# Will this change to a Trainium2 kernel pass its check?

The kernel runs 3 model parts in a row (wan, longf, mobilellm) on the 8 cores of one Trainium2 chip. It is written with Tile and Bass and kept as a source tree under src/, which a build step joins into one file. The check builds it, runs it in the instruction-level simulator with the race detector on, and compares the outputs with a reference. The source before the change passes.

## The change

~~~diff
--- a/src/common/arena.py
+++ b/src/common/arena.py
@@ -2,24 +2,31 @@
 ARENA_BYTES = 206 * 1024
 RING_SLOTS, SLOT_BYTES = 18, 6144
 PAD = 64
+FAR = 5
 def round_up(n):
     return (n + PAD - 1) // PAD * PAD
 def plan(rows, stages, base):
     at = {s: i for i, s in enumerate(stages)}
-    todo = sorted(rows, key=lambda r: (at[r[3]] - at[r[4]], -nbytes(r[1], r[2])))
+    size_of = lambda r: round_up(nbytes(r[1], r[2]))
+    life = lambda r: at[r[4]] - at[r[3]] + 1
+    todo = sorted(rows, key=lambda r: (life(r) < len(stages), -life(r) * size_of(r), r[0]))
     placed, out = [], {}
     for name, shape, dtype, first, last in todo:
         lo, hi, size = at[first], at[last], round_up(nbytes(shape, dtype))
         assert lo <= hi and name not in out, name
-        taken = sorted((o, o + s) for o, s, a, b in placed if a <= hi and b >= lo)
-        offset = 0
-        for a, b in taken:
-            if a - offset >= size:
-                break
-            offset = max(offset, b)
-        assert offset + size <= base, f"{name}: {offset + size} bytes at {first}..{last}, of {base}"
-        placed.append((offset, size, lo, hi))
-        out[name] = (offset, shape, dtype)
+        best = None
+        for offset in sorted({0, *(o + s for o, s, _, _ in placed), *(o - size for o, _, _, _ in placed)}):
+            if offset < 0 or offset + size > base:
+                continue
+            gap = FAR
+            for o, s, a, b in placed:
+                if o < offset + size and offset < o + s:
+                    gap = min(gap, a - hi if a > hi else lo - b)
+            if gap > 0 and (best is None or gap > best[0]):
+                best = (gap, offset)
+        assert best, f"{name}: no {size} bytes at {first}..{last}"
+        placed.append((best[1], size, lo, hi))
+        out[name] = (best[1], shape, dtype)
     return out
 class Arena:
     def __init__(self, ctx, nc, rows, stages):
--- a/src/common/base.py
+++ b/src/common/base.py
@@ -16,7 +16,7 @@
 class Kit:
     def __init__(self, tc, ins, outs):
         self.tc, self.nc, self.ins, self.outs = tc, tc.nc, ins, outs
-        self.sb, self.stream, self.ranks = None, None, None
+        self.sb, self.stream, self.turn = None, None, 0
     def bank(self, b):
         return self.ps[b // 2][:, (b % 2) * 512:(b % 2) * 512 + 512]
     def pair(self, p):
--- a/src/common/exchange.py
+++ b/src/common/exchange.py
@@ -1,21 +1,24 @@
 from concourse.libnrt import CoreAddress
 from concourse.replica_groups import get_dma_mask_from_physical, get_hbm_peer, logical_to_physical_core_id
 from src.common.base import CORES, GROUPS, POOL, SP
+STREAMS = 3
+def broadcast(kit, dst, src, **word):
+    kit.turn += 1
+    with kit.tc.collective(replica_groups=GROUPS, shared_outs=[dst], sems=1, stream=f"chip{kit.turn % STREAMS}") as cc:
+        inc = cc.remote_dma_broadcast_einops(dst, src, remote_sem=cc.sems[0], **word)
+        cc.wait_inc(cc.sems[0], inc, acquire=[dst])
 def gather(kit, dst, src, pattern):
-    with kit.tc.collective(replica_groups=GROUPS, shared_outs=[dst], sems=1) as cc:
-        inc = cc.remote_dma_broadcast_einops(dst, src, remote_sem=cc.sems[0], repeat=pattern)
-        cc.wait_inc(cc.sems[0], inc, acquire=[dst])
+    broadcast(kit, dst, src, repeat=pattern)
 def scatter(kit, dst, src, pattern):
-    with kit.tc.collective(replica_groups=GROUPS, shared_outs=[dst], sems=1) as cc:
-        inc = cc.remote_dma_broadcast_einops(dst, src, remote_sem=cc.sems[0], rearrange=pattern)
-        cc.wait_inc(cc.sems[0], inc, acquire=[dst])
+    broadcast(kit, dst, src, rearrange=pattern)
 def swap(kit, pairs):
-    with kit.tc.collective(replica_groups=GROUPS, shared_outs=[dst for dst, _ in pairs], sems=1, alternate_barrier_sems=True) as cc:
+    outs = [dst for dst, _ in pairs]
+    with kit.tc.collective(replica_groups=GROUPS, shared_outs=outs, sems=1, alternate_barrier_sems=True, stream="pair") as cc:
         for arm in kit.tc.SwitchCoreId([POOL], n=128):
             peer = get_hbm_peer(arm.pa)
             for dst, src in pairs:
                 cc.remote_dma(dst, src, remote_sem=cc.sems[0], pid=peer.peer_pid, routing_id=peer.peer_routing_id, dma_engine_mask=peer.peer_dma_mask)
-        cc.wait_inc(cc.sems[0], 16 * len(pairs), acquire=[dst for dst, _ in pairs])
+        cc.wait_inc(cc.sems[0], 16 * len(pairs), acquire=outs)
 def to_rank0(arm):
     zero = logical_to_physical_core_id(arm.logical - arm.logical % CORES, arm.node_id_4)
     where = CoreAddress.from_physical(zero)
@@ -23,16 +26,15 @@
 def arrivals_at_rank0():
     masks = [get_dma_mask_from_physical(logical_to_physical_core_id(r, 0), logical_to_physical_core_id(0, 0)) for r in range(1, CORES)]
     return sum(bin(m).count("1") for m in masks)
-def collect(kit, pairs):
-    outs = [every for every, _ in pairs]
-    with kit.tc.collective(replica_groups=GROUPS, shared_outs=outs, sems=1, alternate_barrier_sems=True) as cc:
+def collect(kit, whole, parts):
+    with kit.tc.collective(replica_groups=GROUPS, shared_outs=[whole], sems=1, alternate_barrier_sems=True, stream="rank0") as cc:
         for arm in kit.tc.SwitchCoreId([POOL], n=128):
             me = arm.logical % CORES
-            for every, own in pairs if me else ():
-                cc.remote_dma(every[:, me], own, remote_sem=cc.sems[0], **to_rank0(arm))
+            for dst, src in parts(me) if me else ():
+                cc.remote_dma(dst, src, remote_sem=cc.sems[0], **to_rank0(arm))
             if not me:
                 cc.wait_entry_barrier(synchronizes=[])
-                cc.wait_inc(cc.sems[0], arrivals_at_rank0() * len(pairs), acquire=outs)
+                cc.wait_inc(cc.sems[0], arrivals_at_rank0() * len(parts(1)), acquire=[whole])
 def on_rank0(kit, body):
     for arm in kit.tc.SwitchCoreId([SP], n=128):
         if arm.logical % CORES == 0:
--- a/src/longf/config.py
+++ b/src/longf/config.py
@@ -15,7 +15,7 @@
     ("l_stat", [128, 32], F32, "l_qkv", "m_o"), ("l_mix", [128, T], BF, "l_attn", "l_o"), ("l_mix_all", [128, 8, OWN], BF, "l_attn", "l_o"),
     ("l_z", [OWN, D], F32, "l_o", "l_down"), ("l_x1", [OWN, D], F32, "l_o", "l_down"), ("l_x1b", [OWN, D], BF, "l_o", "l_o"),
     ("l_x1t", [128, KT, OWN], BF, "l_o", "l_up"), ("l_hid", [128, HT, OWN], BF, "l_up", "l_down"),
-    ("y1", [OWN, D], BF, "l_down", "m_o"), ("y1_all", [OWN, 8, D], BF, "l_down", "m_o"), ("l_sq", [OWN, D], BF, "l_down", "l_down"),
+    ("y1", [OWN, D], BF, "l_down", "m_o"), ("l_sq", [OWN, D], BF, "l_down", "l_down"),
 ]
 def loads(kit):
     ins, pid, out = kit.ins, kit.pid_sp, []
--- a/src/longf/rows.py
+++ b/src/longf/rows.py
@@ -106,8 +106,6 @@
         s.finish(dve, sb["y1"], sb["l_z"], sb["l_x1"], sb["l_gm"], sb["l_bm"], sb["l_stat"], sb["m_y"], kit.ps[0])
         s.finish(act, sb["l_sq"], sb["eps5"], sb["eps6"], sb["y1"])
         s.finish(pe, sb["l_hid"], sb["ident"], sb["ones_sq"], sb["l_brow"], sb["m_y"])
-def store(engine, kit):
-    out = kit.outs[1][:, :].rearrange("(r u) d -> u r d", u=OWN)
-    engine.dma_start(out=out[:, 1:8, :], in_=kit.sb["y1_all"][:, 1:8, :])
-    engine.dma_start(out=out[:, 0, :], in_=kit.sb["y1"][:])
+def rows_of(whole, y1, r):
+    return [(whole[OWN * r:OWN * (r + 1), :], y1[:])]
 
--- a/src/schedule.py
+++ b/src/schedule.py
@@ -8,7 +8,7 @@
 from src.longf import attention as l_attention, config as longf, enter as l_enter, rows as l_rows
 from src.mobilellm import attention as m_attention, config as mobilellm, enter as m_enter, rows as m_rows
 from src.wan import attention as w_attention, bias as w_bias, config as wan, cross, cross_output, ffn, memkv, mod, norm, output, qkv, query
-from src.wan.tokens import own, store_all
+from src.wan.tokens import own, rows_of
 FIRST, LAST = wan.STAGES[0], mobilellm.STAGES[-1]
 GROUPS_OF_LOADS = ("load_a", "load_x0", "load_x1", "load_b", "load_c", "load_d", "load_e", "load_f", "load_g", "load_h")
 def join_loads(first, second, third):
@@ -38,7 +38,6 @@
     consts.build(kit)
     mod.first(kit)
     nc.scalar.preload_act_table_set(EXP_SET)
-    memkv.keys(kit)
     norm.run(kit)
     norm.rope_tables(kit)
     qkv.keys(kit)
@@ -66,31 +65,39 @@
     nc, sb = kit.nc, kit.sb
     nc.scalar.preload_act_table_set(EXP_SET)
     l_attention.project(kit)
-    collect(kit, [(sb[f"y0_all_{h}"][:], sb[f"y0_{h}"][:]) for h in ("lo", "hi")])
+    halves = [sb["y0_lo"], sb["y0_hi"]]
+    y0 = nc.dram_tensor("y0_whole", list(kit.outs[0].shape), wan.BF)
+    collect(kit, y0[:, :], lambda r: rows_of(y0, halves, r))
     l_attention.attend(kit)
     with section(kit, "mobilellm loads") as s:
         m_enter.load(kit, s, nc.scalar)
     l_rows.output(kit)
-    on_rank0(kit, lambda engine: store_all(engine, kit.outs[0], [(sb[f"y0_all_{h}"], sb[f"y0_{h}"]) for h in ("lo", "hi")]))
+    store_whole(kit, 0, y0, rows_of(y0, halves, 0))
     m_enter.tables(kit)
     l_rows.up(kit)
     m_enter.fold_attention(kit)
     l_rows.down(kit)
     m_enter.spread(kit)
+    m_enter.fold_hidden(kit)
 def mobilellm_layer(kit):
     nc, sb = kit.nc, kit.sb
     nc.scalar.preload_act_table_set(EXP_SET)
-    collect(kit, [(sb["y1_all"][:], sb["y1"][:])])
     m_attention.project(kit)
-    m_enter.fold_hidden(kit)
+    y1 = nc.dram_tensor("y1_whole", list(kit.outs[1].shape), wan.BF)
+    collect(kit, y1[:, :], lambda r: l_rows.rows_of(y1, sb["y1"], r))
     m_attention.attend(kit)
-    on_rank0(kit, lambda engine: l_rows.store(engine, kit))
     m_rows.output(kit)
+    store_whole(kit, 1, y1, l_rows.rows_of(y1, sb["y1"], 0))
     m_rows.up(kit)
     m_rows.down(kit)
     m_rows.total(kit)
-    collect(kit, [(sb["y2_all"][:], sb["y2"][:])])
+    every = sb["y2_all"]
+    collect(kit, every[:], lambda r: [(every[:, r, :], sb["y2"][:])])
     on_rank0(kit, lambda engine: m_rows.store(engine, kit))
+def store_whole(kit, i, whole, own_rows):
+    for dst, src in own_rows:
+        kit.nc.sync.dma_start(out=dst, in_=src)
+    on_rank0(kit, lambda engine: engine.dma_start(out=kit.outs[i][:, :], in_=whole[:, :]))
 def run(tc, ins, outs):
     kit = Kit(tc, ins, outs)
     nc = kit.nc
--- a/src/wan/config.py
+++ b/src/wan/config.py
@@ -13,7 +13,7 @@
     **{f"wan_w_{n}": (None, GROUPED) for n in ("q", "k", "v", "ck", "cv")},
     **{f"wan_{n}": (GROUPED,) for n in ("b_q", "b_k", "b_v", "b_ck", "b_cv", "g_qn", "g_kn", "g_ckn")},
 }
-STAGES = ["w_mod", "w_mem", "w_ln", "w_qkv", "w_attn", "w_mix", "w_o", "w_cq", "w_cross", "w_co", "w_up", "w_down", "w_out"]
+STAGES = ["w_mod", "w_ln", "w_qkv", "w_attn", "w_mix", "w_o", "w_cq", "w_cross", "w_co", "w_up", "w_down", "w_out"]
 BUFFERS = [
     ("cond_rows", [12, 128], BF, "w_mod", "w_mod"), ("cond", [128, 12], BF, "w_mod", "w_attn"),
     ("vec_rows", [90, 128], BF, "w_mod", "w_mod"), ("vecs", [128, 90], F32, "w_mod", "w_up"),
@@ -21,18 +21,18 @@
     ("late", [128, 10], F32, "w_qkv", "w_qkv"), ("late_row", [10, 128], F32, "w_qkv", "w_attn"), ("late_rows", [80, 128], F32, "w_qkv", "w_mix"),
     ("gate_rows", [12, 2, 128], BF, "w_mix", "w_o"),
     ("mod", [128, 72], F32, "w_mod", "w_co"),
-    ("mem", [128, D], BF, "w_mod", "w_mem"), ("mem_t", [128, KT, 128], BF, "w_mem", "w_qkv"),
-    ("mk", [128, G], BF, "w_mem", "w_qkv"), ("memkv", [128, 6, 128], BF, "w_qkv", "w_attn"),
+    ("mem", [128, D], BF, "w_mod", "w_ln"), ("mem_t", [128, KT, 128], BF, "w_ln", "w_qkv"),
+    ("mk", [128, G], BF, "w_ln", "w_qkv"), ("memkv", [128, 6, 128], BF, "w_qkv", "w_attn"),
     ("memkv_all", [128, 8, 6, 128], BF, "w_qkv", "w_cross"),
     ("brow", [128, D], BF, "w_qkv", "w_down"), ("brow_g", [128, 768], BF, "w_mod", "w_qkv"),
-    ("g_q", [128, G], BF, "w_mod", "w_qkv"), ("g_k", [128, G], BF, "w_mod", "w_qkv"), ("g_ck", [128, G], BF, "w_mod", "w_mem"),
+    ("g_q", [128, G], BF, "w_mod", "w_qkv"), ("g_k", [128, G], BF, "w_mod", "w_qkv"), ("g_ck", [128, G], BF, "w_mod", "w_ln"),
     ("g_cq", [128, D], BF, "w_qkv", "w_cq"),
     ("x_half", [128, TILES, D], BF, "w_mod", "w_ln"), ("ln_stat", [128, 84], F32, "w_ln", "w_ln"), ("h_t", [128, KT, 512], BF, "w_ln", "w_qkv"),
     ("cos", [128, TILES, 64], BF, "w_mod", "w_ln"), ("sin", [128, TILES, 64], BF, "w_mod", "w_ln"),
     ("cos2", [128, TILES, 64, 2], BF, "w_ln", "w_qkv"), ("sin2", [128, TILES, 64, 2], BF, "w_ln", "w_qkv"),
     ("raw", [128, 2, TILES, G], BF, "w_qkv", "w_qkv"), ("rope_a", [128, 2, G], BF, "w_qkv", "w_qkv"), ("rope_b", [128, 2, G], BF, "w_qkv", "w_qkv"),
-    ("rot", [128, 2, TILES, G], BF, "w_qkv", "w_qkv"), ("square", [128, 512], BF, "w_mem", "w_cq"),
-    ("ssq", [128, 5], F32, "w_mem", "w_qkv"), ("sum_row", [5, 128], F32, "w_qkv", "w_qkv"), ("sum_rows", [40, 128], F32, "w_qkv", "w_qkv"),
+    ("rot", [128, 2, TILES, G], BF, "w_qkv", "w_qkv"), ("square", [128, 512], BF, "w_ln", "w_cq"),
+    ("ssq", [128, 5], F32, "w_ln", "w_qkv"), ("sum_row", [5, 128], F32, "w_qkv", "w_qkv"), ("sum_rows", [40, 128], F32, "w_qkv", "w_qkv"),
     ("rstd", [128, 5], F32, "w_qkv", "w_qkv"), ("rstd_q", [128, 4], F32, "w_attn", "w_attn"), ("stat", [128, 64], F32, "w_cross", "w_co"),
     ("diag4", [128, 4, 128], BF, "w_qkv", "w_cross"), ("diag_m", [128, 128], BF, "w_qkv", "w_qkv"),
     ("k_own", [128, HEADS, 512], BF, "w_qkv", "w_attn"), ("k_oth", [128, HEADS, 512], BF, "w_qkv", "w_attn"),
@@ -49,7 +49,7 @@
     ("x2_h", [128, D], BF, "w_co", "w_co"), ("h2", [128, KT, 128], BF, "w_co", "w_up"), ("h2_oth", [128, KT, 128], BF, "w_co", "w_up"),
     ("hid", [128, HT, 256], BF, "w_up", "w_down"), ("x2g", [128, HALF], F32, "w_down", "w_down"),
     *((f"part{i}{o}", [128, HALF], BF, "w_down", "w_down") for i in range(2) for o in ("", "_oth")),
-    *((f"y0_{h}", [128, HALF], BF, "w_down", "l_o") for h in ("lo", "hi")), *((f"y0_all_{h}", [128, 8, HALF], BF, "w_down", "l_o") for h in ("lo", "hi")),
+    *((f"y0_{h}", [128, HALF], BF, "w_down", "l_o") for h in ("lo", "hi")),
 ]
 def loads(kit):
     ins, pid, out = kit.ins, kit.pid_sp, []
--- a/src/wan/memkv.py
+++ b/src/wan/memkv.py
@@ -1,6 +1,5 @@
 from src.common.base import ACT, ALU
 from src.common.exchange import gather
-from src.common.lines import section
 from src.wan import config as C
 from src.wan.bias import bias_row
 def project(kit, s, name, psum):
@@ -11,27 +10,29 @@
             last = kit.nc.tensor.matmul(psum, lhsT=kit.sb["mem_t"][:, 6 * i + k, :], rhs=w[:, k, :], start=False, stop=i == 1 and k == 5)
         s.pe.did(last)
         s.drop(f"w_{name}{i}")
-def keys(kit):
+def turn_memory(kit, s):
     nc, sb = kit.nc, kit.sb
-    with section(kit, "wan memory keys") as s:
-        for q in range(3):
-            p = kit.bank16(q)
-            for j in range(4):
-                k = 4 * q + j
-                last = nc.tensor.transpose(p[:, j * 128:(j + 1) * 128], sb["mem"][:, k * 128:(k + 1) * 128], sb["ident"][:])
-            s.pe.did(last)
-            s.act.after(s.pe)
-            s.act.did(nc.scalar.activation(sb["mem_t"][:, 4 * q:4 * q + 4, :], p[:, 0:512].rearrange("p (a b) -> p a b", a=4), ACT.Copy))
-        s.pe.after(s.act)
-        p = kit.bank(3)[:, 0:C.G]
-        project(kit, s, "ck", p)
-        s.act.after(s.pe)
-        s.act.did(nc.scalar.activation(sb["square"][:, 0:C.G], p, ACT.Square, accum_out=sb["ssq"][:, 4:5]))
-        s.dve.after(s.act)
-        s.dve.did(nc.vector.tensor_tensor(out=sb["mk"][:], in0=p, in1=sb["g_ck"][:], op=ALU.mult))
-        s.finish(s.pe, sb["mem"], sb["mem_t"], sb["ident"], sb["ones_sq"], sb["brow_g"])
-        s.finish(s.act, sb["square"], sb["ssq"], kit.ps[0])
-        s.finish(s.dve, sb["mk"], sb["g_ck"], kit.ps[1])
+    for q in range(3):
+        p = kit.bank16(4 + q)
+        for j in range(4):
+            k = 4 * q + j
+            last = nc.tensor.transpose(p[:, j * 128:(j + 1) * 128], sb["mem"][:, k * 128:(k + 1) * 128], sb["ident"][:])
+        s.act.after(s.pe, s.pe.did(last))
+        s.act.did(nc.scalar.activation(sb["mem_t"][:, 4 * q:4 * q + 4, :], p[:, 0:512].rearrange("p (a b) -> p a b", a=4), ACT.Copy))
+    s.finish(s.pe, sb["mem"])
+    s.finish(s.act, kit.ps[2], kit.ps[3], sb["mem_t"])
+def keys(kit, s, psum):
+    nc, sb = kit.nc, kit.sb
+    s.pe.after(s.act)
+    project(kit, s, "ck", psum)
+    s.act.after(s.pe)
+    n = s.act.did(nc.scalar.activation(sb["square"][:, 0:C.G], psum, ACT.Square, accum_out=sb["ssq"][:, 4:5]))
+    s.finish(s.act, sb["square"], sb["ssq"])
+    def gain():
+        s.dve.after(s.act, n)
+        s.dve.did(nc.vector.tensor_tensor(out=sb["mk"][:], in0=psum, in1=sb["g_ck"][:], op=ALU.mult))
+        s.finish(s.dve, sb["mk"], sb["g_ck"], kit.ps[3])
+    return gain
 def values(kit, s, psum):
     project(kit, s, "cv", psum)
     s.act.after(s.pe)
--- a/src/wan/norm.py
+++ b/src/wan/norm.py
@@ -1,7 +1,7 @@
 from src.common.base import ACT, ALU
 from src.common.lines import section
 from src.common.norms import moments, normalize, rsqrt, stats
-from src.wan import config as C
+from src.wan import config as C, memkv
 from src.wan.mod import apply_first
 from src.wan.tokens import half
 def load(kit, s, piece):
@@ -48,8 +48,10 @@
         measure(0)
         a0 = act.n
         measure(1)
+        a1 = act.n
+        memkv.turn_memory(kit, s)
         divide(0, a0)
-        divide(1, act.n)
+        divide(1, a1)
         ready = apply_first(kit, s, kit.bank(4)[:, 0:24])
         act.after(dve, ready)
         pe.after(dve, normal[1])
@@ -63,8 +65,10 @@
                 turn(0, k + 4)
             if k == 5:
                 measure(3)
+                a3 = act.n
+        gain = memkv.keys(kit, s, kit.bank(7)[:, 0:C.G])
         divide(2, a2)
-        divide(3, act.n)
+        divide(3, a3)
         pe.after(dve, normal[3])
         for k in range(C.KT):
             turn(1, k)
@@ -72,7 +76,8 @@
                 modulate(1, k - 3)
         for k in range(C.KT - 3, C.KT):
             modulate(1, k)
-        s.finish(pe, sb["x_half"], sb["ident"], sb["ident_f"], sb["mod_a_rows"])
+        gain()
+        s.finish(pe, sb["x_half"], sb["ident"], sb["ident_f"], sb["mod_a_rows"], sb["ones_sq"], sb["brow_g"], sb["mem_t"])
         s.finish(dve, sb["h_t"], sb["mod"], sb["vecs"], kit.ps[0], kit.ps[1], kit.ps[2])
         s.finish(act, sb["h_t"], sb["ln_stat"], sb["eps6"], kit.ps[1], kit.ps[0])
 def rope_tables(kit):
--- a/src/wan/tokens.py
+++ b/src/wan/tokens.py
@@ -14,13 +14,13 @@
         (dst[64 * t + at:64 * t + at + n, :], src[ds(pid * (2 * n) + lo + n * t, n), :])
         for at, n, lo, _ in PARTS for t in range(2)
     ]
-def store_all(engine, dst, halves):
-    for at, n, lo, hi in PARTS:
-        view = dst[lo:hi, :].rearrange("(r a j) d -> a j r d", a=2, j=n)
+def rows_of(whole, halves, r):
+    out = []
+    for at, n, lo, _ in PARTS:
         for t in range(2):
-            rows = slice(64 * t + at, 64 * t + at + n)
-            for half, (every, own) in enumerate(halves):
-                cols = slice(half * every.shape[2], (half + 1) * every.shape[2])
-                engine.dma_start(out=view[t, :, 1:8, cols], in_=every[rows, 1:8, :])
-                engine.dma_start(out=view[t, :, 0, cols], in_=own[rows, :])
+            first = lo + 2 * n * r + n * t
+            for i, half in enumerate(halves):
+                cols = slice(i * half.shape[1], (i + 1) * half.shape[1])
+                out.append((whole[first:first + n, cols], half[64 * t + at:64 * t + at + n, :]))
+    return out
 
~~~

## Review

The diff moves the memory-key work from its own section into norm.run, on kit.bank16(4 + q) and kit.bank(7), and hands mem_t, ssq and square to new finish calls. The question is which engine writes and reads which bank and tile in norm.run, and in what order, so that the inserted turn_memory and keys can be placed among them.

~~~text
$ cat -n src/wan/norm.py | sed -n '1,80p'
1	from src.common.base import ACT, ALU
2	from src.common.lines import section
3	from src.common.norms import moments, normalize, rsqrt, stats
4	from src.wan import config as C
5	from src.wan.mod import apply_first
6	from src.wan.tokens import half
7	def load(kit, s, piece):
8	    x = kit.sb["x_half"]
9	    s.load(f"load_x{piece}", x, half(x, kit.ins["wan_x"], kit.pid_act % 2, slice(2 * piece, 2 * piece + 2)), kit.nc.scalar)
10	def load_rope(kit, s):
11	    for name in ("cos", "sin"):
12	        s.load("load_d", kit.sb[name], half(kit.sb[name], kit.ins[f"wan_{name}"], kit.pid_sp % 2))
13	def run(kit):
14	    nc, sb = kit.nc, kit.sb
15	    with section(kit, "wan first norm") as s:
16	        pe, dve, act = s.pe, s.dve, s.act
17	        st = [sb["ln_stat"][:, 21 * i:21 * i + 21] for i in range(C.TILES)]
18	        normal, turned, emptied = {}, {}, {}
19	        def measure(i):
20	            for c in range(3):
21	                stats(s, sb["x_half"][:, i, :], st[i], c, 3)
22	            moments(s, st[i], 3)
23	            act.after(dve)
24	            rsqrt(s, st[i][:, 20:21], st[i][:, 19:20], "eps6")
25	        def divide(i, n):
26	            dve.after(act, n)
27	            x = sb["x_half"][:, i, :]
28	            normal[i] = normalize(s, x, x, st[i][:, 18:19], st[i][:, 20:21])
29	        def turn(b, k):
30	            j = 12 * b + k
31	            p = kit.bank16(j % 4)[:, 0:256]
32	            if j >= 4:
33	                pe.after(*emptied[j - 4])
34	            for a in range(2):
35	                i = 2 * b + a
36	                last = nc.tensor.transpose(p[:, a * 128:(a + 1) * 128], sb["x_half"][:, i, k * 128:(k + 1) * 128], sb["ident"][:])
37	            turned[j] = pe.did(last)
38	        def modulate(b, k):
39	            j = 12 * b + k
40	            p, out = kit.bank16(j % 4)[:, 0:256], sb["h_t"][:, k, 256 * b:256 * b + 256]
41	            scale, shift = sb["mod"][:, 12 + k:13 + k], sb["mod"][:, k:k + 1]
42	            if k % 2:
43	                dve.after(pe, turned[j])
44	                emptied[j] = (dve, dve.did(nc.vector.tensor_scalar(out=out, in0=p, scalar1=scale, scalar2=shift, op0=ALU.mult, op1=ALU.add)))
45	            else:
46	                act.after(pe, turned[j])
47	                emptied[j] = (act, act.did(nc.scalar.activation(out, p, ACT.Identity, scale=scale, bias=shift)))
48	        measure(0)
49	        a0 = act.n
50	        measure(1)
51	        divide(0, a0)
52	        divide(1, act.n)
53	        ready = apply_first(kit, s, kit.bank(4)[:, 0:24])
54	        act.after(dve, ready)
55	        pe.after(dve, normal[1])
56	        for k in range(4):
57	            turn(0, k)
58	        measure(2)
59	        a2 = act.n
60	        for k in range(C.KT):
61	            modulate(0, k)
62	            if k + 4 < C.KT:
63	                turn(0, k + 4)
64	            if k == 5:
65	                measure(3)
66	        divide(2, a2)
67	        divide(3, act.n)
68	        pe.after(dve, normal[3])
69	        for k in range(C.KT):
70	            turn(1, k)
71	            if k >= 3:
72	                modulate(1, k - 3)
73	        for k in range(C.KT - 3, C.KT):
74	            modulate(1, k)
75	        s.finish(pe, sb["x_half"], sb["ident"], sb["ident_f"], sb["mod_a_rows"])
76	        s.finish(dve, sb["h_t"], sb["mod"], sb["vecs"], kit.ps[0], kit.ps[1], kit.ps[2])
77	        s.finish(act, sb["h_t"], sb["ln_stat"], sb["eps6"], kit.ps[1], kit.ps[0])
78	def rope_tables(kit):
79	    nc, sb = kit.nc, kit.sb
80	    with section(kit, "wan rotary tables") as s:
~~~

norm.run lines 48 to 56 show measure(0), measure(1), divide, then apply_first on kit.bank(4)[:, 0:24]; the diff puts turn_memory, which writes kit.bank16(4 + q), ahead of it, so bank 4 would serve both. From the import at line 5 the question is which engine writes bank 4 in apply_first and what it waits for first.

~~~text
$ cat -n src/wan/mod.py | sed -n '1,75p'
1	from src.common.base import ACT, ALU, BF
2	from src.common.exchange import gather
3	from src.common.lines import section
4	from src.wan import config as C
5	def load(kit, s):
6	    sb, ins, act = kit.sb, kit.ins, kit.nc.scalar
7	    s.load("load_a", sb["cond_rows"], [(sb["cond_rows"][:], ins["wan_cond"][:, :].rearrange("o (a b) -> (o a) b", b=128))], act)
8	    rows, blocks = sb["vec_rows"], lambda x: x.rearrange("(a b) -> a b", b=128)
9	    s.load("load_a", rows, [
10	        (rows[0:72, :], blocks(ins["wan_b_mod"][:])), (rows[72:89, :], blocks(ins["wan_b_up"][0:2176])),
11	        (rows[89:90, :], blocks(ins["wan_b_up"][2112:2240])),
12	    ], act)
13	def columns(kit, s, names, per, blocks, psum):
14	    views = [s.weights(n) for n in names]
15	    for b in range(blocks):
16	        for k in range(C.KT):
17	            w = views[k // per][:, k % per, b * 128:(b + 1) * 128]
18	            last = kit.nc.tensor.matmul(psum[:, b:b + 1], lhsT=w, rhs=kit.sb["cond"][:, k:k + 1], start=k == 0, stop=k == C.KT - 1)
19	    s.pe.did(last)
20	    for n in names:
21	        s.drop(n)
22	def first(kit):
23	    nc, sb = kit.nc, kit.sb
24	    with section(kit, "wan modulation a") as s:
25	        pe, dve, act = s.pe, s.dve, s.act
26	        cond, vecs, cols, rows = kit.bank16(7)[:, 0:12], kit.bank16(6)[:, 0:90], kit.bank(5)[:, 0:3], kit.bank(4)[0:3, 0:128]
27	        pe.did(nc.tensor.transpose(cond, sb["cond_rows"][:, :], sb["ident"][0:12, 0:12]))
28	        act.after(pe)
29	        act.did(nc.scalar.activation(sb["cond"][:], cond, ACT.Silu))
30	        pe.did(nc.tensor.transpose(vecs, sb["vec_rows"][:, :], sb["ident"][0:90, 0:90]))
31	        dve.after(pe)
32	        dve.did(nc.vector.tensor_copy(sb["vecs"][:], vecs))
33	        s.finish(dve, sb["vecs"])
34	        pe.after(act)
35	        columns(kit, s, ["w_mod_a0", "w_mod_a1"], 6, 3, cols)
36	        dve.after(pe)
37	        dve.did(nc.vector.tensor_copy(sb["mod_a"][:], cols))
38	        pe.after(dve)
39	        pe.did(nc.tensor.transpose(rows, sb["mod_a"][:], sb["ident_f"][:]))
40	        dve.after(pe)
41	        dve.did(nc.vector.tensor_copy(sb["mod_a_row"][:], rows))
42	        s.finish(dve, sb["mod_a"], sb["mod_a_row"], kit.ps[3], kit.ps[2])
43	        s.finish(pe, sb["cond_rows"], sb["vec_rows"], sb["cond"], sb["ident"], sb["ident_f"])
44	    gather(kit, sb["mod_a_rows"][:], sb["mod_a_row"][:], "R p f -> S (R p) f")
45	def apply_first(kit, s, psum):
46	    nc, sb = kit.nc, kit.sb
47	    s.pe.did(nc.tensor.transpose(psum, sb["mod_a_rows"][:], sb["ident_f"][0:24, 0:24]))
48	    s.dve.after(s.pe)
49	    s.dve.did(nc.vector.tensor_tensor(out=sb["mod"][:, 0:24], in0=psum, in1=sb["vecs"][:, 0:24], op=ALU.add))
50	    s.dve.after(s.dve)
51	    return s.dve.did(nc.vector.tensor_scalar(out=sb["mod"][:, 12:24], in0=sb["mod"][:, 12:24], scalar1=1.0, scalar2=None, op0=ALU.add))
52	def second(kit, s, psum):
53	    columns(kit, s, ["w_mod_b0", "w_mod_b1", "w_mod_b2"], 4, 6, psum)
54	    s.dve.after(s.pe)
55	    return s.dve.did(kit.nc.vector.tensor_copy(kit.sb["late"][:, 4:10], psum))
56	def spread(kit):
57	    nc, sb = kit.nc, kit.sb
58	    with section(kit, "wan modulation spread") as s:
59	        pe, dve = s.pe, s.dve
60	        psum = kit.bank(7)[:, 0:80]
61	        pe.did(nc.tensor.transpose(psum, sb["late_rows"][:], sb["ident_f"][0:80, 0:80]))
62	        dve.after(pe)
63	        by_core = lambda x, n: x.rearrange("p (r b) -> p r b", b=n)
64	        dve.did(nc.vector.tensor_tensor(out=by_core(sb["mod"][:, 24:72], 6), in0=by_core(psum, 10)[:, :, 4:10], in1=by_core(sb["vecs"][:, 24:72], 6), op=ALU.add))
65	        pe.after(dve)
66	        for a, at in enumerate((24, 60)):
67	            p = kit.bank(6 - a)[0:12, 0:128]
68	            pe.did(nc.tensor.transpose(p, sb["mod"][:, at:at + 12], sb["ident_f"][:]))
69	            dve.after(pe)
70	            dve.did(nc.vector.tensor_copy(sb["gate_rows"][:, a, :], p))
71	        dve.did(nc.vector.tensor_scalar(out=sb["mod"][:, 48:60], in0=sb["mod"][:, 48:60], scalar1=1.0, scalar2=None, op0=ALU.add))
72	        s.finish(dve, sb["mod"], sb["gate_rows"], sb["vecs"], kit.ps[2], kit.ps[3])
73	        s.finish(pe, sb["ident_f"], sb["late_rows"])
74	    line = nc.dram_tensor("wan_gates", [2, C.D], BF)
75	    nc.scalar.dma_start(out=line[:, :].rearrange("a (b f) -> b a f", f=128), in_=sb["gate_rows"][:])
~~~

Line 47 of src/wan/mod.py answers: the tensor engine transposes into that bank with no wait stated, while turn_memory has the scalar engine read bank 4; the same tile mod_a_rows comes from the gather at line 44. Hazards so far: bank 4 overwritten early, ps[2] and ps[3] finished twice, arena overlap, stream barriers, DRAM stores. The question is what section, after, did and finish order.

~~~text
$ cat -n src/common/lines.py | sed -n '1,80p'
1	from contextlib import contextmanager
2	class Line:
3	    def __init__(self, engine, sem):
4	        self.engine, self.sem, self.n = engine, sem, 0
5	    def did(self, inst, by=1):
6	        inst.then_inc(self.sem, by)
7	        self.n += by
8	        return self.n
9	    def after(self, line, n=None):
10	        self.engine.wait_ge(line.sem, line.n if n is None else n)
11	class Section:
12	    def __init__(self, kit):
13	        nc, sem = kit.nc, kit.sems
14	        self.kit, self.done, self.loaded, self.read, self.groups = kit, {}, {}, {}, {}
15	        self.pe, self.dve, self.act = Line(nc.tensor, sem["pe"]), Line(nc.vector, sem["dve"]), Line(nc.scalar, sem["act"])
16	        self.pool, self.sp = Line(nc.gpsimd, sem["pool"]), Line(nc.sync, sem["sp"])
17	    def finish(self, line, *tensors, n=None):
18	        self.done.setdefault((line.sem, line.n if n is None else n), []).extend(t[:] for t in tensors)
19	    def load(self, group, tensor, parts, engine=None):
20	        engine = engine or self.kit.nc.sync
21	        sem = self.kit.sems[group]
22	        entry = self.groups.setdefault(group, [sem, 0, []])
23	        for dst, src in parts:
24	            engine.dma_start(out=dst, in_=src).then_inc(sem, 16)
25	            entry[1] += 16
26	        entry[2].append(tensor)
27	    def weights(self, name, line=None):
28	        stream = self.kit.stream
29	        slot = stream.slot(name)
30	        if slot in self.loaded:
31	            (line or self.pe).engine.wait_ge(stream.sems[slot], self.loaded[slot])
32	        return stream.get(name)
33	    def drop(self, name, line=None, n=None):
34	        stream, line = self.kit.stream, line or self.pe
35	        n = line.n if n is None else n
36	        slot = stream.slot(name)
37	        self.read[slot] = (line, n)
38	        self.sp.after(line, n)
39	        count = stream.release_into(name, self.loaded.get(slot, 0))
40	        if count:
41	            self.loaded[slot] = count
42	    def prefetch(self, count):
43	        stream = self.kit.stream
44	        for _ in range(count):
45	            slot, n = stream.start_into()
46	            self.loaded[slot] = n
47	    def keep(self, *names):
48	        stream = self.kit.stream
49	        for name in names:
50	            self.read[stream.slot(name)] = (self.pe, self.pe.n)
51	    def close(self):
52	        stream = self.kit.stream
53	        for slot, (line, n) in self.read.items():
54	            if slot not in self.loaded:
55	                self.finish(line, stream.slots[slot], n=n)
56	        for line in (self.pe, self.dve, self.act, self.pool, self.sp):
57	            if line.n:
58	                self.done.setdefault((line.sem, line.n), [])
59	        for sem, n, tensors in self.groups.values():
60	            self.done.setdefault((sem, n), []).extend(t[:] for t in tensors)
61	        for slot, n in self.loaded.items():
62	            self.done.setdefault((stream.sems[slot], n), []).append(stream.slots[slot][:])
63	@contextmanager
64	def section(kit, name):
65	    s = Section(kit)
66	    with kit.tc.tile_critical(name=name, done=s.done):
67	        yield s
68	        s.close()
~~~

src/common/lines.py answers: the waits that this file writes inside a section are explicit wait_ge calls by an engine, did increments, and finish merely records tensors under a semaphore count handed to tile_critical. turn_memory holds no pe.after. From bank and bank16 in the diff the question is whether bank(4)[:, 0:24] and bank16(4)[:, 0:512] name the same bytes of PSUM.

~~~text
$ cat -n src/common/base.py | sed -n '1,60p'
1	from concourse import bass, mybir
2	BF, F32, U8 = mybir.dt.bfloat16, mybir.dt.float32, mybir.dt.uint8
3	ALU, ACT, AX = mybir.AluOpType, mybir.ActivationFunctionType, mybir.AxisListType
4	PE, DVE, SCALAR, POOL, SP = (
5	    mybir.EngineType.PE, mybir.EngineType.DVE, mybir.EngineType.Activation, mybir.EngineType.Pool, mybir.EngineType.SP,
6	)
7	CORES = 8
8	GROUPS = [list(range(CORES))]
9	EXP_SET = "natural_log_exp_and_others"
10	SIZE = {BF: 2, F32: 4, U8: 1}
11	def nbytes(shape, dtype):
12	    n = SIZE[dtype]
13	    for d in shape[1:]:
14	        n *= d
15	    return n
16	class Kit:
17	    def __init__(self, tc, ins, outs):
18	        self.tc, self.nc, self.ins, self.outs = tc, tc.nc, ins, outs
19	        self.sb, self.stream, self.ranks = None, None, None
20	    def bank(self, b):
21	        return self.ps[b // 2][:, (b % 2) * 512:(b % 2) * 512 + 512]
22	    def pair(self, p):
23	        return self.ps[p][:, :]
24	    def bank16(self, b):
25	        return self.bank(b).bitcast(BF)
26	def ds(start, size):
27	    return bass.ds(start, size)
~~~

From the import at line 3 of src/wan/norm.py: measure(0), measure(1), divide(0) and divide(1) stand around the inserted turn_memory and before apply_first. The question is whether stats, moments, rsqrt or normalize make the tensor engine wait for the scalar engine, which would be the missing guard of bank 4.

~~~text
$ cat -n src/common/norms.py | sed -n '1,60p'
1	from src.common.base import ACT, ALU
2	def rsqrt(s, out, x, eps, scale=1.0):
3	    act = s.act
4	    act.did(act.engine.activation(out, x, ACT.Ln, bias=s.kit.sb[eps][0:x.shape[0], :], scale=scale))
5	    act.after(act)
6	    return act.did(act.engine.activation(out, out, ACT.Exp, scale=-0.5))
7	def stats(s, x, st, c, chunks):
8	    n = x.shape[1] // chunks
9	    return s.dve.did(s.dve.engine.bn_stats(out=st[:, 6 * c:6 * c + 6], in_=x[:, c * n:(c + 1) * n]))
10	def moments(s, st, chunks):
11	    s.dve.after(s.dve)
12	    end = 6 * chunks
13	    return s.dve.did(s.dve.engine.bn_aggr(out=st[:, end:end + 2], in_=st[:, 0:end].rearrange("p (c s) -> p c s", s=6)))
14	def normalize(s, out, x, mean, rstd):
15	    return s.dve.did(s.dve.engine.tensor_scalar(out=out, in0=x, scalar1=mean, scalar2=rstd, op0=ALU.subtract, op1=ALU.mult))
~~~

base.py lines 20 to 25 show that bank16(4) is a bitcast of bank(4), so both views begin at the same bytes of ps[2]; norms.py gives no wait to the tensor engine. From the tile_critical call in src/common/lines.py the question is which library lines define it and whether it adds waits between instructions inside.

~~~text
$ grep -rnE 'tile_critical|def collective|alternate_barrier_sems|class _?TileCritical' lib/concourse
(library or docs, not printed)
~~~

The grep pointed to the stub lib/concourse/tile_rust.pyi, line 849 for tile_critical and line 829 on ordering in its body, and to line 1303 of lib/concourse/bass.py. The question, still open for bank 4, is what waits Tile adds within such a body, and what done= with one tensor under two semaphores does.

~~~text
$ cat -n lib/concourse/tile_rust.pyi | sed -n '820,895p'
(library or docs, not printed)
~~~

The stub lines said that strict_bb_all_engine_barrier orders nothing in such a body and gave the done signature, but not whether Tile adds waits inside or how two done entries for one tensor are taken; both remain open. From the name tile_critical the question is what the pages in docs/ state about these two points.

~~~text
$ grep -rnE 'tile_critical|done=|shared_outs|stream=' docs
(library or docs, not printed)
~~~

The grep pointed to docs/trainium-docs/programming-models/02-tile.md: line 118 says that Tile adds no waits between the instructions of a section's body, and line 147 says that a tile listed under more than one key counts as done only when every one of those values is reached, which closes the double finish of ps[2]. From names the diff removes, the question is whether a use of them is left in src.

~~~text
$ grep -rnE 'w_mem"|y1_all|y0_all|store_all|\.ranks|l_rows\.store|collect\(|on_rank0\(|memkv\.|bank\(4\)|bank16\(4|Arena\(' src
src/wan/tokens.py:17:def store_all(engine, dst, halves):
src/wan/norm.py:53:        ready = apply_first(kit, s, kit.bank(4)[:, 0:24])
src/wan/config.py:16:STAGES = ["w_mod", "w_mem", "w_ln", "w_qkv", "w_attn", "w_mix", "w_o", "w_cq", "w_cross", "w_co", "w_up", "w_down", "w_out"]
src/wan/config.py:24:    ("mem", [128, D], BF, "w_mod", "w_mem"), ("mem_t", [128, KT, 128], BF, "w_mem", "w_qkv"),
src/wan/config.py:25:    ("mk", [128, G], BF, "w_mem", "w_qkv"), ("memkv", [128, 6, 128], BF, "w_qkv", "w_attn"),
src/wan/config.py:28:    ("g_q", [128, G], BF, "w_mod", "w_qkv"), ("g_k", [128, G], BF, "w_mod", "w_qkv"), ("g_ck", [128, G], BF, "w_mod", "w_mem"),
src/wan/config.py:34:    ("rot", [128, 2, TILES, G], BF, "w_qkv", "w_qkv"), ("square", [128, 512], BF, "w_mem", "w_cq"),
src/wan/config.py:35:    ("ssq", [128, 5], F32, "w_mem", "w_qkv"), ("sum_row", [5, 128], F32, "w_qkv", "w_qkv"), ("sum_rows", [40, 128], F32, "w_qkv", "w_qkv"),
src/wan/config.py:52:    *((f"y0_{h}", [128, HALF], BF, "w_down", "l_o") for h in ("lo", "hi")), *((f"y0_all_{h}", [128, 8, HALF], BF, "w_down", "l_o") for h in ("lo", "hi")),
src/wan/mod.py:26:        cond, vecs, cols, rows = kit.bank16(7)[:, 0:12], kit.bank16(6)[:, 0:90], kit.bank(5)[:, 0:3], kit.bank(4)[0:3, 0:128]
src/wan/qkv.py:72:        memkv.values(kit, s, kit.bank(6)[:, 0:C.G])
src/wan/qkv.py:98:        memkv.turn(kit, s, kit.bank(6)[:, 0:C.G], sb["diag_m"][:])
src/mobilellm/attention.py:34:                last = nc.tensor.transpose(kit.bank16(4 + j)[0:n, 128 * i:128 * i + 128], flat[:, lo:lo + n], sb["ident"][:])
src/mobilellm/attention.py:54:            src = kit.bank16(4 + j)[0:width, 0:512]
src/schedule.py:11:from src.wan.tokens import own, store_all
src/schedule.py:41:    memkv.keys(kit)
src/schedule.py:49:    memkv.share(kit)
src/schedule.py:69:    collect(kit, [(sb[f"y0_all_{h}"][:], sb[f"y0_{h}"][:]) for h in ("lo", "hi")])
src/schedule.py:74:    on_rank0(kit, lambda engine: store_all(engine, kit.outs[0], [(sb[f"y0_all_{h}"], sb[f"y0_{h}"]) for h in ("lo", "hi")]))
src/schedule.py:83:    collect(kit, [(sb["y1_all"][:], sb["y1"][:])])
src/schedule.py:87:    on_rank0(kit, lambda engine: l_rows.store(engine, kit))
src/schedule.py:92:    collect(kit, [(sb["y2_all"][:], sb["y2"][:])])
src/schedule.py:93:    on_rank0(kit, lambda engine: m_rows.store(engine, kit))
src/schedule.py:99:        kit.sb = Arena(ctx, nc, rows, wan.STAGES + longf.STAGES + mobilellm.STAGES)
src/common/base.py:19:        self.sb, self.stream, self.ranks = None, None, None
src/common/exchange.py:26:def collect(kit, pairs):
src/common/exchange.py:36:def on_rank0(kit, body):
src/longf/config.py:18:    ("y1", [OWN, D], BF, "l_down", "m_o"), ("y1_all", [OWN, 8, D], BF, "l_down", "m_o"), ("l_sq", [OWN, D], BF, "l_down", "l_down"),
src/longf/rows.py:111:    engine.dma_start(out=out[:, 1:8, :], in_=kit.sb["y1_all"][:, 1:8, :])
src/longf/enter.py:34:            p = kit.bank16(4 + j)[:, 0:384]
~~~

This list closes the name question: each listed use of w_mem, y0_all, y1_all, store_all and ranks stands on a line that the diff removes or replaces. Next comes the diff's stream= argument, with alternate_barrier_sems or without. The question is what the library says of the streams of a collective, as to barriers, semaphores and order.

~~~text
$ grep -rnE 'SETS_IN_TURN|stream: |stream=|[Ss]treams? (of|is|are|has|have|can|must|may|that|with)|barrier sems|barrier_sems' lib/concourse/bass.py
(library or docs, not printed)
~~~

The grep pointed to lines 1303 and 1768 of lib/concourse/bass.py, of which line 1768 tests a stream tuple; the rule on order was not in those lines. From line 1768 the question is how a stream selects its semaphore set, and whether several streams on one group can be refused or share semaphores.

~~~text
$ cat -n lib/concourse/bass.py | sed -n '1715,1794p'
(library or docs, not printed)
~~~

Lines 1720 to 1772 of bass.py show a list of barrier semaphore ids kept for each key of replica groups and stream; the order across streams and a refusal were not shown and stay open. From the arena hunk the question is how Arena places the planned offsets.

~~~text
$ cat -n src/common/arena.py | sed -n '1,75p'
1	from src.common.base import BF, F32, U8, nbytes
2	ARENA_BYTES = 206 * 1024
3	RING_SLOTS, SLOT_BYTES = 18, 6144
4	PAD = 64
5	def round_up(n):
6	    return (n + PAD - 1) // PAD * PAD
7	def plan(rows, stages, base):
8	    at = {s: i for i, s in enumerate(stages)}
9	    todo = sorted(rows, key=lambda r: (at[r[3]] - at[r[4]], -nbytes(r[1], r[2])))
10	    placed, out = [], {}
11	    for name, shape, dtype, first, last in todo:
12	        lo, hi, size = at[first], at[last], round_up(nbytes(shape, dtype))
13	        assert lo <= hi and name not in out, name
14	        taken = sorted((o, o + s) for o, s, a, b in placed if a <= hi and b >= lo)
15	        offset = 0
16	        for a, b in taken:
17	            if a - offset >= size:
18	                break
19	            offset = max(offset, b)
20	        assert offset + size <= base, f"{name}: {offset + size} bytes at {first}..{last}, of {base}"
21	        placed.append((offset, size, lo, hi))
22	        out[name] = (offset, shape, dtype)
23	    return out
24	class Arena:
25	    def __init__(self, ctx, nc, rows, stages):
26	        region = ctx.enter_context(nc.sbuf_tensor("arena", [128, ARENA_BYTES], U8))
27	        base = nc.lookup_mloc(region).addr
28	        self.ring = [
29	            nc.alloc_sbuf_tensor_at(f"ring{i}", [128, SLOT_BYTES // 2], BF, offset=base + i * SLOT_BYTES)
30	            for i in range(RING_SLOTS)
31	        ]
32	        above = base + RING_SLOTS * SLOT_BYTES
33	        self.of = {
34	            name: nc.alloc_sbuf_tensor_at(name, list(shape), dtype, offset=above + offset)
35	            for name, (offset, shape, dtype) in plan(rows, stages, ARENA_BYTES - RING_SLOTS * SLOT_BYTES).items()
36	        }
37	        self.ps = [ctx.enter_context(nc.psum_tensor(f"ps{i}", [128, 1024], F32)) for i in range(4)]
38	    def __getitem__(self, name):
39	        return self.of[name]
~~~

The arena lines show tensors allocated at planned offsets in 206 * 1024 bytes; how Tile tracks shared bytes was not shown. By its gap > 0 test the new plan rejects overlapping bytes in overlapping stages. Capacity, stream order and DRAM stores stay open. The question now is whether the unguarded bank 4 is what the check reports.

## Verdict

1. The change moves the memory keys into norm.run, repacks the arena, splits collectives into streams and collects y0 and y1 in DRAM.
2. Before, the memory transposes had their own section on bank16(0) to bank16(2), and apply_first used bank(4) in norm.run (norm.py line 53), with no scalar-engine read of that bank there.
3. Now turn_memory transposes into bank16(4), bank16(5) and bank16(6). The scalar engine copies each to mem_t after waiting for the tensor engine. bank16(4) is a bitcast of bank(4) (base.py lines 20 to 25), so apply_first's first 24 F32 columns are the first bytes that the q = 0 copy reads.
4. apply_first issues its transpose with no pe.after (mod.py line 47). turn_memory has none, and norms.py has none in stats, moments, rsqrt or normalize. The next, pe.after(dve, normal[1]), comes after that transpose. Waits between the section's own instructions are explicit, and the Tile page says that Tile adds none between them.
5. The scalar engine reaches the q = 0 copy after the rsqrt work of measure(0) and measure(1), so the tensor engine can overwrite bank 4 first. This likely fires.
6. Double finish of ps[2]: closed by the page's rule on several keys. Arena overlap: closed by gap > 0. Removed names w_mem, y0_all, y1_all, store_all and ranks: closed by the grep.
7. Arena capacity, order across streams and the DRAM stores remain open; they weigh less than step 5.

Forecast: data race.

## The check

~~~text
tile_stack_wan_longf_mobilellm.py: 33 modules, 1903 lines
E   concourse.bass_interp.WorkerRaceCondition: Worker process crashed during simulation: 2 (exit code 1), 3 (exit code 1), 5 (exit code 1), 6 (exit code 1), 7 (exit code 1), 8 (exit code 1)
E   Worker 2 raised bass_rust.PsumBankConflict: PSUM bank conflict (core 1): PE WRITE(ps2) and the earlier Activation READ(ps2) both use PSUM bank 4, partitions 0-31, and nothing orders them: the earlier instruction is Activation instruction #19 and engine PE is only synchronized with Activation instructions through #14. Two engines may not access one 2048-byte PSUM bank within the same 32-partition quadrant at the same time, reads included and whether or not their bytes overlap (here partitions 0-127 on Activation and 0-127 on PE): the bank is one single-ported RAM per partition and the hardware does not arbitrate. On trn2 the NEFF runs to completion and NRT reports TRAINIUM_NC_ERROR_TYPE_PSUM_COLLISION (NRT_EXEC_COMPLETED_WITH_ERR, code 1004), a colliding read can return corrupted data and a colliding Activation or DVE write is mostly dropped; measured for every pairing of a PE write, an Activation read or write and a DVE read or write in one block, clean across quadrants and across banks. Order the two with a semaphore wait, or put them on different banks. (neuron-cc's scheduler f
E   Prior Instruction I-473 : ACT Activation wait:S[dve]>=10 out=[dt.bfloat16@timed_kernel/mem_t_171_set:[[1536, 128], [1, 512]]] in=[dt.bfloat16@ps2_set:[[2048, 128], [1, 512]], 0, 1, 0] func=ActivationFunctionType.Copy  update:S[act]++1 layer=timed_kernel
E   Current Instruction I-490 :  PE Matmult wait:S[DMAHOSTGEN0_88]>=16 out=[dt.float32@ps2_set:[[1024, 128], [1, 24]]] in=[dt.float32@timed_kernel/ident_f_112_set:[[128, 24], [1, 24]], dt.float32@timed_kernel/mod_a_rows_242_set:[[128, 24], [1, 128]]] start_tensor_calc=True stop_tensor_calc=True is_transpose=True tile_size=(32, 128) tile_position=(0, 0)  update:S[pe]++1 layer=timed_kernel
E   Prior READ AP: PhysicalAccessPattern(ap=[[2048, 128], [1, 512]], offset=0, dtype=dt.bfloat16, dynamic_ap_info=None, memref='ps2', memsetref='ps2_set', shape_register=None, bass_ap=None)
E   Current WRITE AP: PhysicalAccessPattern(ap=[[1024, 128], [1, 24]], offset=0, dtype=dt.float32, dynamic_ap_info=None, memref='ps2', memsetref='ps2_set', shape_register=None, bass_ap=None)
E   Prior Instruction Traceback:
E     File "test_sim_stack_wan_longf_mobilellm.py", line 1161, in test_tile_stack_wan_longf_mobilellm
E       _rtest()
E     File "test_sim_stack_wan_longf_mobilellm.py", line 867, in test_tile_stack_wan_longf_mobilellm
E       _ret = tile_stack_wan_longf_mobilellm_kernel(tc, ins, outs)
E     File "src/main.py:7, in tile_stack_wan_longf_mobilellm_kernel
E       schedule__run(tc, ins, outs)
E     File "src/schedule.py:111, in schedule__run
E       schedule__wan_layer(kit)
E     File "src/schedule.py:41, in schedule__wan_layer
E       wan_norm__run(kit)
E     File "src/wan/norm.py:52, in wan_norm__run
E       wan_memkv__turn_memory(kit, s)
E     File "src/wan/memkv.py:21, in wan_memkv__turn_memory
E       s.act.did(nc.scalar.activation(sb["mem_t"][:, 4 * q:4 * q + 4, :], p[:, 0:512].rearrange("p (a b) -> p a b", a=4), common_base__ACT.Copy))
E   Current Instruction Traceback:
E     File "test_sim_stack_wan_longf_mobilellm.py", line 1161, in test_tile_stack_wan_longf_mobilellm
E       _rtest()
E     File "test_sim_stack_wan_longf_mobilellm.py", line 867, in test_tile_stack_wan_longf_mobilellm
E       _ret = tile_stack_wan_longf_mobilellm_kernel(tc, ins, outs)
E     File "src/main.py:7, in tile_stack_wan_longf_mobilellm_kernel
E       schedule__run(tc, ins, outs)
E     File "src/schedule.py:111, in schedule__run
E       schedule__wan_layer(kit)
E     File "src/schedule.py:41, in schedule__wan_layer
E       wan_norm__run(kit)
E     File "src/wan/norm.py:55, in wan_norm__run
E       ready = wan_mod__apply_first(kit, s, kit.bank(4)[:, 0:24])
E     File "src/wan/mod.py:47, in wan_mod__apply_first
E       s.pe.did(nc.tensor.transpose(psum, sb["mod_a_rows"][:], sb["ident_f"][0:24, 0:24]))
E   (The other workers' errors are in this exception's `raised`, and on stderr.)
1 failed
~~~

## Finding the cause

The question about bank 4 is answered: PsumBankConflict names the transpose at src/wan/mod.py:47 and the q = 0 copy at src/wan/memkv.py:21, so the data race is confirmed. The question now is whether check.log holds an error of another kind or at other lines from the other workers, before a patch is chosen.

~~~text
$ grep -rnE 'raised |PSUM bank conflict|Race|src/wan/(mod|memkv|norm)\.py' check.log
365:E   concourse.bass_interp.WorkerRaceCondition: Worker process crashed during simulation: 2 (exit code 1), 3 (exit code 1), 5 (exit code 1), 6 (exit code 1), 7 (exit code 1), 8 (exit code 1)
366:E   Worker 2 raised bass_rust.PsumBankConflict: PSUM bank conflict (core 1): PE WRITE(ps2) and the earlier Activation READ(ps2) both use PSUM bank 4, partitions 0-31, and nothing orders them: the earlier instruction is Activation instruction #19 and engine PE is only synchronized with Activation instructions throug
385:E     File "src/wan/norm.py:52, in wan_norm__run
387:E     File "src/wan/memkv.py:21, in wan_memkv__turn_memory
402:E     File "src/wan/norm.py:55, in wan_norm__run
404:E     File "src/wan/mod.py:47, in wan_mod__apply_first
~~~

A cure may use another bank than 4 for apply_first, or a wait. From the diff, keys runs on kit.bank(7) later in the same section. The question is which banks and waits the changed norm.py and memkv.py now name, to see whether bank 7 is free at the time of apply_first.

~~~text
$ grep -rnE 'bank\(|bank16\(|kit\.ps\[|pe\.after|act\.after|dve\.after' src/wan
src/wan/norm.py:23:            act.after(dve)
src/wan/norm.py:26:            dve.after(act, n)
src/wan/norm.py:31:            p = kit.bank16(j % 4)[:, 0:256]
src/wan/norm.py:33:                pe.after(*emptied[j - 4])
src/wan/norm.py:40:            p, out = kit.bank16(j % 4)[:, 0:256], sb["h_t"][:, k, 256 * b:256 * b + 256]
src/wan/norm.py:43:                dve.after(pe, turned[j])
src/wan/norm.py:46:                act.after(pe, turned[j])
src/wan/norm.py:55:        ready = apply_first(kit, s, kit.bank(4)[:, 0:24])
src/wan/norm.py:56:        act.after(dve, ready)
src/wan/norm.py:57:        pe.after(dve, normal[1])
src/wan/norm.py:69:        gain = memkv.keys(kit, s, kit.bank(7)[:, 0:C.G])
src/wan/norm.py:72:        pe.after(dve, normal[3])
src/wan/norm.py:81:        s.finish(dve, sb["h_t"], sb["mod"], sb["vecs"], kit.ps[0], kit.ps[1], kit.ps[2])
src/wan/norm.py:82:        s.finish(act, sb["h_t"], sb["ln_stat"], sb["eps6"], kit.ps[1], kit.ps[0])
src/wan/query.py:12:            dve.after(pe, ends[c])
src/wan/query.py:13:            ready = dve.did(nc.vector.tensor_tensor(out=sb["q2"][:, cut(c)], in0=kit.bank(c), in1=sb["g_cq"][:, cut(c)], op=ALU.mult))
src/wan/query.py:14:            act.after(dve, ready)
src/wan/query.py:15:            act.after(act)
src/wan/query.py:16:            act.did(nc.scalar.activation(sb["square"][:, 0:512], kit.bank(c), ACT.Square, accum_out=sb["cq"][:, c:c + 1]))
src/wan/query.py:17:            pe.after(dve, ready)
src/wan/query.py:18:            p = kit.bank16(3 + c)
src/wan/query.py:19:            dve.after(pe, turn(kit, s, c, sb["q2"], p))
src/wan/query.py:21:            s.finish(dve, kit.ps[(3 + c) // 2], sb["q2_t"])
src/wan/query.py:22:        dve.after(act)
src/wan/query.py:24:        act.after(dve)
src/wan/query.py:26:        dve.after(act)
src/wan/query.py:29:        s.finish(act, sb["square"], sb["eps6"], kit.ps[0], kit.ps[1])
src/wan/cross.py:13:                pe.after(act, exped[g - 2])
src/wan/cross.py:21:            dve.after(pe, scored)
src/wan/cross.py:23:            dve.after(dve)
src/wan/cross.py:24:            act.after(dve, dve.did(nc.vector.tensor_scalar(out=top, in0=top, scalar1=scale, scalar2=None, op0=ALU.mult)))
src/wan/cross.py:30:            dve.after(act, exped[g])
src/wan/cross.py:32:            dve.after(dve)
src/wan/cross.py:34:                dve.after(pe, turned[g - 1])
src/wan/cross.py:40:            pe.after(dve, ready)
src/wan/cross.py:42:                pe.after(act, emptied[g - 1][0])
src/wan/cross.py:43:                pe.after(dve, emptied[g - 1][1])
src/wan/cross.py:53:            act.after(pe, first)
src/wan/cross.py:55:            dve.after(pe, turned[g])
src/wan/cross.py:58:            o = kit.bank(6 + g % 2)
(150 lines in all)
~~~

check.log answers: its matches give this conflict, at these lines, for worker 2 alone. The second list was cut at 40 of 150 lines and did not show memkv.py, but the diff gives its banks as 4 to 6, and norm.py line 69 gives bank 7 to keys. The question is whether apply_first on bank 7 clears the check.

The message names a tensor-engine write to ps2 in PSUM bank 4, the transpose at src/wan/mod.py:47, against the scalar-engine read at src/wan/memkv.py:21, the q = 0 copy into mem_t. The change calls memkv.turn_memory in norm.run at norm.py:52 on kit.bank16(4 + q), ahead of apply_first on kit.bank(4) at norm.py:55. The tensor engine passes from its third group of memory transposes to apply_first with no wait for the scalar engine, which does its copies after the rsqrt work. Bank 7 is free then: keys first uses it at norm.py:69, after pe.after(s.act), and the scalar engine has by then waited for ready at norm.py:56, which follows the vector engine's read of apply_first's result.

~~~diff
--- a/src/wan/norm.py
+++ b/src/wan/norm.py
@@ -52,7 +52,7 @@
         memkv.turn_memory(kit, s)
         divide(0, a0)
         divide(1, a1)
-        ready = apply_first(kit, s, kit.bank(4)[:, 0:24])
+        ready = apply_first(kit, s, kit.bank(7)[:, 0:24])
         act.after(dve, ready)
         pe.after(dve, normal[1])
         for k in range(4):
~~~

The conflict on bank 4 should be gone and the memory transposes keep their overlap with the norm, since no wait is added. The check likely passes; what remains unproved is the order across the collective streams and the DRAM stores of y0 and y1, which the failed run did not reach.

~~~text
tile_stack_wan_longf_mobilellm.py: 33 modules, 1903 lines
Relative error of output 0 in the simulator: 2.558e-03
Relative error of output 1 in the simulator: 4.796e-03
Relative error of output 2 in the simulator: 6.058e-03
1 passed
~~~

## Why

The change calls memkv.turn_memory in norm.run ahead of apply_first. The tensor engine transposes memory into banks 4, 5 and 6, and the scalar engine copies each into mem_t. apply_first's transpose at src/wan/mod.py:47 then wrote bank 4 of ps2, and no wait ordered it after the q = 0 copy at src/wan/memkv.py:21. The run raised PsumBankConflict for these two instructions: the copy was Activation instruction #19, and the tensor engine was synchronized with Activation instructions only through #14. Moving apply_first to bank 7 was the only edit after that run, and the check passed.

In this section, apply_first's transpose without a wait for the scalar engine held on a bank which that engine had not read earlier there (bank 4 before the change, bank 7 at the end), and failed on bank 4 after turn_memory's copy from it.

Read before the verdict: src/wan/norm.py:1-80, src/wan/mod.py:1-75, src/common/lines.py:1-80, src/common/base.py:1-60, src/common/norms.py:1-60, lib/concourse/tile_rust.pyi:820-895, lib/concourse/bass.py:1715-1794, src/common/arena.py:1-75.
